# Will this change to a Trainium2 kernel pass its check?

The kernel runs 3 model parts in a row (ditl, santa, persimmon) on the 8 cores of one Trainium2 chip. It is written with Tile and Bass and kept as a source tree under src/, which a build step joins into one file. The check builds it, runs it in the instruction-level simulator with the race detector on, and compares the outputs with a reference. The source before the change passes.

## The change

~~~diff
--- a/src/common/consts.py
+++ b/src/common/consts.py
@@ -1,5 +1,5 @@
 from concourse import mybir
-from src.common.types import ADD, AX, BF16, F32, KB, P
+from src.common.types import ADD, AX, BF16, F32, KB, P, POW
 TABLE = {
     "ident": ([P, P], BF16, 0),
     "ones": ([P, P], BF16, 256),
@@ -15,6 +15,7 @@
     "first8": ([P, 8], BF16, 3488),
     "stack": ([P, 64], BF16, 3520),
     "pairs": ([48, 24], F32, 3648),
+    "unused": ([P, 1], F32, 3776),
     "parity": ([48, 2], F32, 3744),
 }
 NEG = -(2.0**100)
@@ -38,6 +39,10 @@
         nc.gpsimd.memset(mask[:], 0.0)
         pick(out=mask[:], in_=mask[:], pattern=[[step, P]], compare_op=ge, fill=NEG, base=0, channel_multiplier=-step)
     nc.gpsimd.memset(c.fold[:], 0.0)
+    ready_pool(env)
+def ready_pool(env, rows=slice(0, P)):
+    c = env.consts
+    env.nc.gpsimd.tensor_tensor(out=c.unused[rows], in0=c.ones32[rows, 0:1], in1=c.minus_half[rows], op=POW)
 def build_sums(env):
     nc, c = env.nc, env.consts
     add = lambda out, in_: nc.vector.tensor_reduce(out=out, in_=in_, axis=AX, op=ADD)
--- a/src/ditl/layer.py
+++ b/src/ditl/layer.py
@@ -65,7 +65,7 @@
         warm.up(env, 4, 7)
         mod.columns(env, m, 1, 1)
         mod.gate(env, m, 0, 0)
-        warm.up(env, 5, 7)
+        warm.up(env, 8, 7)
 def feed_forward_half(env, load_next):
     m = env.ditl
     out.run(env, m)
--- a/src/persimmon/layer.py
+++ b/src/persimmon/layer.py
@@ -1,4 +1,4 @@
-from src.common import exchange
+from src.common import consts, exchange
 from src.persimmon import keys, ln, out, plan, prepare, proj, scores, softmax, values, weights
 from src.persimmon import rotate as turns
 def load(env):
@@ -6,6 +6,7 @@
     prepare.load(env, m)
 def coefficients(env):
     prepare.coefficients(env, env.persimmon)
+    consts.ready_pool(env, ln.ROWS)
 def turn_keys(env):
     keys.turn(env, env.persimmon)
 def load_projection(env, i):
--- a/src/santa/layer.py
+++ b/src/santa/layer.py
@@ -38,7 +38,7 @@
         attention.run(env, m)
         for g, mix in ((1, m.mix1), (0, m.mix0)):
             exchange.scatter(cc, 3, m.mixes[:, :, :, 64 * g : 64 * g + 48], mix[:], "R p h (S i) -> S p R h i", wait=g == 0, acquire=m.mixes[:])
-    warm.up(env, 32, 3)
+    warm.up(env, 16, 3)
     at = {name: env.pack_b.at[name][0] for name in env.pack_b.at}
     with tc.collective(replica_groups=ALL, shared_outs=[env.y0_all[:, :, :], m.h2s1[:]], sems=2) as cc:
         ditl.finish(env, cc, 1)
~~~

## Review

The change adds a tile named unused, two extra Pool power operations and new warm-up counts. This read of src/common/consts.py is to find out where the table places each constant, which engine fills ones32 and minus_half, and in what order.

~~~text
$ cat -n src/common/consts.py | sed -n '1,80p'
1	from concourse import mybir
2	from src.common.types import ADD, AX, BF16, F32, KB, P
3	TABLE = {
4	    "ident": ([P, P], BF16, 0),
5	    "ones": ([P, P], BF16, 256),
6	    "blocks": ([P, 4, P], BF16, 512),
7	    "causal": ([P, P], BF16, 1536),
8	    "causal_t": ([P, P], BF16, 1792),
9	    "ident32": ([P, P], F32, 2048),
10	    "ones32": ([P, P], F32, 2560),
11	    "minus_half": ([P, 1], F32, 3072),
12	    "sixteen": ([P, 16], F32, 3104),
13	    "fold": ([P, 3, 48], BF16, 3168),
14	    "eight": ([P, 8], F32, 3456),
15	    "first8": ([P, 8], BF16, 3488),
16	    "stack": ([P, 64], BF16, 3520),
17	    "pairs": ([48, 24], F32, 3648),
18	    "parity": ([48, 2], F32, 3744),
19	}
20	NEG = -(2.0**100)
21	def build(env):
22	    nc, c = env.nc, env.arena.table("const", TABLE)
23	    env.consts = c
24	    pick, eq = nc.gpsimd.affine_select, mybir.AluOpType.is_equal
25	    nc.gpsimd.memset(c.ones32[:], 1.0)
26	    pick(out=c.ident32[:], in_=c.ones32[:], pattern=[[-1, P]], compare_op=eq, fill=0.0, base=0, channel_multiplier=1)
27	    nc.gpsimd.memset(c.ones[:], 1.0)
28	    pick(out=c.ident[:], in_=c.ones[:], pattern=[[-1, P]], compare_op=eq, fill=0.0, base=0, channel_multiplier=1)
29	    nc.gpsimd.memset(c.minus_half[:], -0.5)
30	    return c
31	def build_rest(env):
32	    nc, c = env.nc, env.consts
33	    pick, eq, ge = nc.gpsimd.affine_select, mybir.AluOpType.is_equal, mybir.AluOpType.is_ge
34	    for b in range(4):
35	        for lo in (0, 64):
36	            pick(out=c.blocks[lo : lo + 64, b, :], in_=c.ones[lo : lo + 64, :], pattern=[[0, P]], compare_op=eq, fill=0.0, base=-b, channel_multiplier=1)
37	    for mask, step in ((c.causal, 1), (c.causal_t, -1)):
38	        nc.gpsimd.memset(mask[:], 0.0)
39	        pick(out=mask[:], in_=mask[:], pattern=[[step, P]], compare_op=ge, fill=NEG, base=0, channel_multiplier=-step)
40	    nc.gpsimd.memset(c.fold[:], 0.0)
41	def build_sums(env):
42	    nc, c = env.nc, env.consts
43	    add = lambda out, in_: nc.vector.tensor_reduce(out=out, in_=in_, axis=AX, op=ADD)
44	    add(c.sixteen[:], c.ident32[:].rearrange("p (r i) -> p i r", i=16))
45	    for t in range(3):
46	        nc.vector.tensor_copy(c.fold[:, t, 16 * t : 16 * t + 16], c.sixteen[:])
47	    add(c.eight[:], c.ident32[:].rearrange("p (r i) -> p r i", i=16))
48	    nc.vector.tensor_copy(c.first8[:], c.ident[:, 0:128:16])
49	    for lo in (0, 64):
50	        nc.vector.tensor_copy(c.stack[lo : lo + 64, :], c.ident[lo : lo + 64, lo : lo + 64])
51	    add(c.pairs[:], c.ident32[0:48, 0:48].rearrange("p (g b) -> p g b", b=2))
52	    add(c.parity[:], c.ident32[0:48, 0:48].rearrange("p (g b) -> p b g", b=2))
~~~

Constants fill bytes 3744 to 3751 with parity and unused begins at 3776; ones32 and minus_half are filled by Pool memsets in build. Where is POW defined, and who uses it, the arena table, warm.up and the consts functions?

~~~text
$ grep -rnE 'POW|arena\.table|\.table\(|def table|warm\.up|consts\.build|coefficients\(|build_rest|build_sums|\.pow\b|ROWS|minus_half' src
src/ditl/layer.py:22:    m = env.ditl = env.arena.table("a", plan.TABLE)
src/ditl/layer.py:27:        c = consts.build(env)
src/ditl/layer.py:33:        consts.build_rest(env)
src/ditl/layer.py:43:        consts.build_sums(env)
src/ditl/layer.py:44:        warm.up(env, 5, 7)
src/ditl/layer.py:61:        warm.up(env, 8, 7)
src/ditl/layer.py:65:        warm.up(env, 4, 7)
src/ditl/layer.py:68:        warm.up(env, 5, 7)
src/ditl/layer.py:73:    warm.up(env, 5, 7)
src/ditl/ln.py:7:    ready = norm.normalise(nc, s, m.xn[:], norm.chunks(x), m.work, 2, cfg.EPS, c.minus_half)
src/ditl/ln.py:24:        s.free(s.dve, m.x, m.xn, m.work, c.minus_half)
src/ditl/ln.py:26:        s.free(s.pool, m.work, c.minus_half)
src/ditl/out.py:36:        s.free(s.pool, m.work, c.minus_half)
src/common/norm.py:1:from src.common.types import ADD, BF16, MUL, POW, SUB
src/common/norm.py:4:def normalise(nc, s, out, x, work, groups, eps, minus_half, rows=slice(0, 128)):
src/common/norm.py:12:    n = s.pool.up(nc.gpsimd.tensor_tensor(out=r, in0=w[:, at + 2 : at + 3], in1=minus_half[rows], op=POW))
src/common/arena.py:18:    def table(self, layer, rows):
src/common/consts.py:11:    "minus_half": ([P, 1], F32, 3072),
src/common/consts.py:22:    nc, c = env.nc, env.arena.table("const", TABLE)
src/common/consts.py:29:    nc.gpsimd.memset(c.minus_half[:], -0.5)
src/common/consts.py:31:def build_rest(env):
src/common/consts.py:41:def build_sums(env):
src/common/types.py:8:POW = mybir.AluOpType.pow
src/santa/layer.py:8:    env.santa = env.arena.table("b", plan.TABLE)
src/santa/layer.py:19:        warm.up(env, 6, 7)
src/santa/layer.py:35:        warm.up(env, 12, 3)
src/santa/layer.py:41:    warm.up(env, 32, 3)
src/santa/layer.py:48:    persimmon.coefficients(env)
src/santa/layer.py:51:    warm.up(env, 8, 5)
src/santa/ln.py:12:        ready = norm.normalise(nc, s, m.xn[:], norm.chunks(x), m.work, 2, cfg.EPS, c.minus_half)[-1]
src/santa/ln.py:20:        s.free(s.dve, x, m.xn, m.work, m.xt, c.minus_half, *a.banks(0))
src/santa/ln.py:23:        s.free(s.pool, m.work, c.minus_half)
src/santa/ln.py:26:    ready = norm.normalise(nc, s, m.xn2[:], norm.chunks(m.x1), m.work, 4, cfg.EPS, c.minus_half)
src/santa/out.py:29:        s.free(s.pool, m.work, c.minus_half)
src/persimmon/layer.py:5:    m = env.persimmon = env.arena.table("c", plan.TABLE)
src/persimmon/layer.py:7:def coefficients(env):
src/persimmon/layer.py:8:    prepare.coefficients(env, env.persimmon)
src/persimmon/ln.py:5:ROWS = slice(64, 112)
src/persimmon/ln.py:9:        n = norm.normalise(nc, s, m.xn[ROWS], [part[ROWS] for part in x], m.work, 4, cfg.EPS, c.minus_half, ROWS)[-1]
src/persimmon/ln.py:13:            last = nc.tensor.transpose(ps[:, k * 48 : (k + 1) * 48], m.xn[ROWS, k:2048:16], c.ident[ROWS, ROWS])
(45 lines in all)
~~~

The placement of the const table is not yet seen. Which files does src hold?

~~~text
$ wc -l src/*
    1 src/NAME
  206 src/build.py
   28 src/common/arena.py
    6 src/common/bias.py
   15 src/common/columns.py
   52 src/common/consts.py
    9 src/common/env.py
   36 src/common/exchange.py
   18 src/common/groups.py
   26 src/common/norm.py
   26 src/common/section.py
   37 src/common/stream.py
   17 src/common/tokens.py
   14 src/common/types.py
    8 src/common/warm.py
    8 src/common/weights.py
   58 src/ditl/attention.py
    6 src/ditl/config.py
   41 src/ditl/ffn.py
   90 src/ditl/layer.py
   38 src/ditl/ln.py
   56 src/ditl/mod.py
   36 src/ditl/out.py
   70 src/ditl/pipeline.py
   42 src/ditl/plan.py
   49 src/ditl/qkv.py
   21 src/ditl/weights.py
   23 src/main.py
    6 src/persimmon/config.py
   22 src/persimmon/keys.py
   45 src/persimmon/layer.py
   22 src/persimmon/ln.py
   15 src/persimmon/out.py
   40 src/persimmon/plan.py
   25 src/persimmon/prepare.py
   21 src/persimmon/proj.py
   51 src/persimmon/rotate.py
   22 src/persimmon/scores.py
   25 src/persimmon/softmax.py
   48 src/persimmon/values.py
   13 src/persimmon/weights.py
   68 src/santa/attention.py
    6 src/santa/config.py
   61 src/santa/ffn.py
   39 src/santa/fold.py
  131 src/santa/layer.py
   37 src/santa/ln.py
   42 src/santa/out.py
   45 src/santa/plan.py
   54 src/santa/qkv.py
   14 src/santa/weights.py
   10 src/schedule.py
 1899 total
~~~

POW stands at line 8 of src/common/types.py, and src/common/norm.py line 12 uses the same operation on minus_half. Arena placement is in src/common/arena.py: where do the bytes of the const table begin and end?

~~~text
$ cat -n src/common/arena.py | sed -n '1,28p'
1	from src.common.types import F32, KB, P
2	SLAB = 207 * KB
3	BANK = 512
4	class Arena:
5	    def __init__(self, nc, stack):
6	        self.nc = nc
7	        self.base = -(-nc.sbuf_base // 32) * 32
8	        self.slab = stack.enter_context(nc.sbuf_tensor("slab", [P, SLAB // 4], F32))
9	        assert nc.sbuf_base == self.base + SLAB
10	        pairs = [nc.alloc_psum_tensor(f"pair{i}", [P, 2, BANK], F32) for i in range(2)]
11	        self.psum = [pairs[0], pairs[0], pairs[1], pairs[1], *(nc.alloc_psum_tensor(f"bank{i}", [P, 1, BANK], F32) for i in range(4, 8))]
12	    def place(self, name, shape, dtype, at):
13	        size = 4 if dtype == F32 else 2
14	        for d in shape[1:]:
15	            size *= d
16	        assert at % 32 == 0 and at + size <= SLAB, (name, at, size)
17	        return self.nc.alloc_sbuf_tensor_at(name, list(shape), dtype, offset=self.base + at)
18	    def table(self, layer, rows):
19	        out = Table()
20	        for name, (shape, dtype, at) in rows.items():
21	            setattr(out, name, self.place(f"{layer}_{name}", shape, dtype, at))
22	        return out
23	    def bank(self, i, n=1):
24	        return self.psum[i][:, :, :] if n == 2 else self.psum[i][:, i % 2 if i < 4 else 0, :]
25	    def banks(self, *which):
26	        return list({id(self.psum[i]): self.psum[i] for i in which}.values())
27	class Table:
28	    pass
~~~

This look at src/santa/layer.py: what stands before and after the changed warm-up at line 41 and the coefficients call at line 48?

~~~text
$ cat -n src/santa/layer.py | sed -n '1,80p'
1	from src.common import exchange, warm
2	from src.common.types import ALL
3	from src.ditl import layer as ditl
4	from src.persimmon import layer as persimmon
5	from src.persimmon import weights as persimmon_weights
6	from src.santa import attention, ffn, fold, ln, out, plan, qkv, weights
7	def load(env):
8	    env.santa = env.arena.table("b", plan.TABLE)
9	    env.pack_b = fold.load(env, env.santa)
10	    env.nc.vector.memset(env.santa.mixes[:], 0.0)
11	def early(env):
12	    nc, m = env.nc, env.santa
13	    env.pack_b.turn(nc, env.arena.bank(3), env.consts.ident)
14	    fold.bias(env, m)
15	    weights.out(env, range(4))
16	def attention_half(env):
17	    tc, m, x = env.tc, env.santa, env.ditl.y
18	    with tc.collective(replica_groups=ALL, shared_outs=[m.xs0[:], m.xs1[:], m.kvs[:], m.mixes[:]], sems=4) as cc:
19	        warm.up(env, 6, 7)
20	        ln.first(env, m, x)
21	        env.pack_b.out(env.nc, m.cols[:], "b_q", "b_m")
22	        fold.bias_out(env, m)
23	        exchange.gather(cc, 0, m.xs1[:], m.xt[:, 1], "R p k i -> S p R k i")
24	        qkv.keys_values(env, m)
25	        exchange.gather(cc, 2, m.kvs[:], m.kv[:], "R p k t -> S p R k t")
26	        exchange.gather(cc, 1, m.xs0[:], m.xt[:, 0], "R p k i -> S p R k i")
27	        env.stream.hold()
28	        weights.out(env, range(4, 8))
29	        weights.up(env, (0, 1))
30	        out.load(env, m)
31	        persimmon.load(env)
32	        env.stream.hold()
33	        weights.up(env, (2, 3))
34	        persimmon_weights.keys(env)
35	        warm.up(env, 12, 3)
36	        qkv.queries(env, m)
37	        qkv.order(env, m)
38	        attention.run(env, m)
39	        for g, mix in ((1, m.mix1), (0, m.mix0)):
40	            exchange.scatter(cc, 3, m.mixes[:, :, :, 64 * g : 64 * g + 48], mix[:], "R p h (S i) -> S p R h i", wait=g == 0, acquire=m.mixes[:])
41	    warm.up(env, 32, 3)
42	    at = {name: env.pack_b.at[name][0] for name in env.pack_b.at}
43	    with tc.collective(replica_groups=ALL, shared_outs=[env.y0_all[:, :, :], m.h2s1[:]], sems=2) as cc:
44	        ditl.finish(env, cc, 1)
45	        out.run(env, m, x, (at["g_m"], at["b_m"]))
46	        exchange.gather(cc, 0, m.h2s1[:], m.h2[:, 1], "R p k i -> S p R k i")
47	    env.b_up = at["b_up"]
48	    persimmon.coefficients(env)
49	    persimmon.turn_keys(env)
50	    out.add_bias(env, m)
51	    warm.up(env, 8, 5)
52	def down(env, cc, slot, g, nb):
53	    m = env.santa
54	    part = ffn.down(env, m, g, nb)
55	    exchange.scatter(cc, slot, getattr(m, f"z{nb}")[:], part[:], "R (S i) t f -> S (R i) t f", i=16)
56	def add_up(env, cc, slot, g, nb, which):
57	    m, dst = env.santa, env.y1[g][nb]
58	    y = ffn.add_up(env, m, g, nb, which, env.persimmon.work if g else None)
59	    exchange.to_core_0(env, cc, slot, [dst[r] for r in range(8)], y, dst)
60	def store(env, g, nb):
61	    cols = slice(nb * 512, (nb + 1) * 512)
62	    with exchange.on_core_0(env):
63	        env.nc.sync.dma_start(out=env.outs[1][384 * g : 384 * g + 384, cols].rearrange("(r i) f -> r i f", i=48), in_=env.y1[g][nb])
64	def block_1(env):
65	    tc, m, stream = env.tc, env.santa, env.stream
66	    stream.hold()
67	    weights.down(env)
68	    landing = [m.h2s0[:], m.z0[:], m.z1[:], m.z2[:], m.z3[:], env.y1[1][0:2]]
69	    with tc.collective(replica_groups=ALL, shared_outs=landing, sems=7) as cc:
70	        for part in range(4):
71	            ffn.up(env, m, 1, part, env.b_up, hold_pool=part == 0)
72	            stream.pause()
73	            if part == 0:
74	                exchange.gather(cc, 6, m.h2s0[:], m.h2[:, 0], "R p k i -> S p R k i")
75	        ditl.store(env, (0,))
76	        for nb in range(4):
77	            down(env, cc, nb, 1, nb)
78	            stream.pause()
79	            if nb == 0:
80	                ditl.store(env, (2,))
~~~

This look at src/common/warm.py: which PSUM bank and semaphores do warm-up products use, and does a count depend on the first argument?

~~~text
$ cat -n src/common/warm.py | sed -n '1,8p'
1	from src.common.section import section
2	def up(env, n, bank, which=0):
3	    nc, c, ps = env.nc, env.consts, env.arena.bank(bank)
4	    with section(env, "warm", which) as s:
5	        for _ in range(n):
6	            last = nc.tensor.matmul(ps, c.ones[:], c.blocks[:].rearrange("p b f -> p (b f)"), start=True, stop=True)
7	        s.pe.up(last)
8	        s.free(s.pe, c.ones, c.blocks, *env.arena.banks(bank))
~~~

Arena tables lay tensors at fixed offsets without an overlap test (lines 12 to 22), and warm-up reads blocks and writes one bank inside a section. Does a ditl tile cover byte 3776?

~~~text
$ cat -n src/ditl/plan.py | sed -n '1,42p'
1	from src.common.types import BF16, F32, KB
2	A = 4 * KB
3	TABLE = {
4	    "x": ([128, 1024], BF16, A),
5	    "x1": ([128, 1024], F32, A + 2 * KB),
6	    "xn": ([128, 1024], BF16, A + 6 * KB),
7	    "work": ([128, 64], F32, A + 8 * KB),
8	    "own": ([128, 32], F32, A + 8 * KB + 256),
9	    "cond": ([1, 128], BF16, A + 40 * KB),
10	    "th": ([1, 128], F32, A + 41 * KB),
11	    "srow": ([1, 128], BF16, A + 42 * KB),
12	    "sc": ([128, 1], BF16, A + 8 * KB + 448),
13	    "cols": ([128, 48], F32, A + 8 * KB + 480),
14	    "bmod": ([128, 96], F32, A + 8 * KB + 672),
15	    "rows": ([96, 128], BF16, A + 9 * KB + 32),
16	    "part0": ([16, 128], BF16, A + 9 * KB + 288),
17	    "part1": ([32, 128], BF16, A + 9 * KB + 544),
18	    "y": ([128, 1024], BF16, A + 10 * KB),
19	    "pt": ([128, 2, 8, 512], BF16, A + 12 * KB),
20	    "hid": ([128, 32, 128], BF16, A + 28 * KB),
21	    "h": ([128, 8, 128], BF16, A + 28 * KB),
22	    "qo": ([128, 8, 128], BF16, A + 30 * KB),
23	    "ko": ([128, 8, 128], BF16, A + 32 * KB),
24	    "vo": ([128, 8, 128], BF16, A + 34 * KB),
25	    "brow": ([128, 1024], BF16, A + 76 * KB),
26	    "q": ([128, 2, 2, 8, 64], BF16, A + 44 * KB),
27	    "k": ([128, 2, 8, 128], BF16, A + 48 * KB),
28	    "v": ([128, 8, 2, 65], BF16, A + 52 * KB),
29	    "mw": ([128, 4, 128], BF16, A + 54 * KB + 256),
30	    "mixq": ([128, 8, 128], BF16, A + 55 * KB + 256),
31	    "rec": ([128, 4, 4], F32, A + 57 * KB + 256),
32	    "mix0": ([128, 512], BF16, A + 58 * KB),
33	    "mix1": ([128, 512], BF16, A + 59 * KB),
34	    "mixes": ([128, 8, 2, 64], BF16, A + 60 * KB),
35	    "h2": ([128, 8, 128], BF16, A + 62 * KB),
36	    "gate0": ([128, 1024], F32, A + 68 * KB),
37	    "gate1": ([128, 1024], F32, A + 72 * KB),
38	    "tmp": ([128, 1024], F32, A + 80 * KB),
39	    "z0": ([8, 2048], BF16, A + 84 * KB),
40	    "z1": ([8, 4096], BF16, A + 88 * KB),
41	    "bgate": ([1, 2, 1024], BF16, A + 96 * KB),
42	}
~~~

This look at src/santa/plan.py: does a santa tile cover byte 3776?

~~~text
$ cat -n src/santa/plan.py | sed -n '1,45p'
1	from src.common.types import BF16, F32, KB
2	A = 4 * KB
3	T = A + 196 * KB
4	TABLE = {
5	    "wf": ([128, 8, 512], BF16, A + 44 * KB),
6	    "ga": ([128, 2, 2, 8], BF16, A + 58 * KB + 512),
7	    "ga32": ([128, 2, 2, 8], F32, A + 58 * KB + 576),
8	    "fold": ([128, 2, 256], F32, A + 59 * KB),
9	    "rows": ([44, 128], BF16, A + 96 * KB),
10	    "cols": ([128, 44], F32, T + 6688),
11	    "bias": ([128, 4], F32, T + 6880),
12	    "work": ([128, 64], F32, A + 8 * KB),
13	    "brow": ([128, 1024], BF16, A),
14	    "xn": ([128, 1024], BF16, A + 6 * KB),
15	    "xt": ([128, 2, 8, 48], BF16, A + 40 * KB),
16	    "xs0": ([128, 8, 8, 48], BF16, A + 12 * KB),
17	    "xs1": ([128, 8, 8, 48], BF16, A + 18 * KB),
18	    "kv": ([128, 2, 96], BF16, A + 42 * KB),
19	    "kvs": ([128, 8, 2, 96], BF16, A + 24 * KB),
20	    "q": ([128, 2, 768], BF16, A + 28 * KB),
21	    "kt": ([128, 768], BF16, A + 31 * KB),
22	    "vt": ([128, 768], BF16, A + 32 * KB + 512),
23	    "v": ([128, 6, 128], BF16, A + 34 * KB),
24	    "mixes": ([128, 8, 2, 128], BF16, A + 36 * KB),
25	    "p": ([128, 3, 768], BF16, A + 44 * KB),
26	    "pt": ([128, 2, 768], BF16, A + 49 * KB),
27	    "mixq": ([128, 2, 128], BF16, A + 52 * KB),
28	    "nm": ([128, 12], F32, A + 52 * KB + 512),
29	    "sums": ([128, 12], F32, A + 52 * KB + 576),
30	    "rec": ([128, 12], F32, A + 52 * KB + 640),
31	    "mix0": ([128, 2, 384], BF16, A + 64 * KB),
32	    "mix1": ([128, 2, 384], BF16, A + 65 * KB + 512),
33	    "x1": ([128, 2048], F32, A + 12 * KB),
34	    "xn2": ([128, 2048], BF16, A + 20 * KB),
35	    "h2": ([128, 2, 16, 48], BF16, A + 24 * KB),
36	    "h2s1": ([128, 8, 16, 48], BF16, A + 40 * KB),
37	    "h2s0": ([128, 8, 16, 48], BF16, A + 52 * KB),
38	    "hid0": ([128, 8, 384], BF16, A + 28 * KB),
39	    "hid1": ([128, 8, 384], BF16, A + 34 * KB),
40	    "part0": ([128, 3, 512], BF16, A + 20 * KB),
41	    "part1": ([128, 3, 512], BF16, A + 23 * KB),
42	    "part2": ([128, 3, 512], BF16, A),
43	    **{f"z{i}": ([128, 3, 512], BF16, A + (64 + 3 * i) * KB) for i in range(4)},
44	    **{f"y{i}": ([128, 512], BF16, A + (4 + i) * KB) for i in range(4)},
45	}
~~~

This look at src/persimmon/plan.py: does a persimmon tile cover byte 3776?

~~~text
$ cat -n src/persimmon/plan.py | sed -n '1,40p'
1	from src.common.types import BF16, F32, KB
2	A = 4 * KB
3	T = A + 196 * KB
4	TABLE = {
5	    "xn": ([128, 2048], BF16, A + 34 * KB),
6	    "h": ([128, 16, 48], BF16, A + 38 * KB),
7	    "hs": ([128, 16, 48], BF16, A + 40 * KB),
8	    "t": ([128, 768], F32, A),
9	    "qkv": ([48, 3, 4, 64], F32, A),
10	    "qd": ([48, 4, 2, 64], BF16, A + 3 * KB),
11	    "v": ([48, 4, 64], BF16, A + 39 * KB + 512),
12	    "rot": ([48, 2, 4, 64], F32, A + 26 * KB),
13	    "t2": ([48, 2, 4, 64], F32, A + 10 * KB),
14	    "sel": ([128, 192, 8], F32, A + 40 * KB),
15	    "px": ([128, 24, 9, 8], BF16, A + 46 * KB),
16	    "rec": ([128, 192], F32, A + 50 * KB),
17	    "u": ([128, 192], BF16, A + 51 * KB),
18	    "vp": ([64, 192], F32, A + 34 * KB),
19	    "mixes": ([128, 8, 2, 48], BF16, A + 36 * KB + 512),
20	    "ys": ([48, 8, 256], BF16, A),
21	    "bias": ([48, 3, 256], BF16, T),
22	    "base": ([48, 256], F32, T + 1536),
23	    "xr": ([48, 256], BF16, T + 2560),
24	    "bo": ([48, 256], BF16, T + 3072),
25	    "y": ([48, 256], BF16, T + 2560),
26	    "qm": ([128, 24, 2, 8], BF16, T + 4096),
27	    "s9": ([128, 24, 9], F32, T + 4864),
28	    "p9": ([128, 24, 9], BF16, T + 5728),
29	    "e9": ([128, 24, 9], F32, A + 34 * KB + 768),
30	    "small": ([128, 4, 32], F32, A + 35 * KB + 608),
31	    "mix": ([128, 2, 48], BF16, A + 9 * KB + 256),
32	    "gb": ([128, 2, 16], BF16, A + 9 * KB + 448),
33	    "gains": ([48, 2, 64], BF16, A + 9 * KB + 512),
34	    "angle": ([48, 2, 16], BF16, A + 9 * KB + 768),
35	    "cf": ([48, 2, 64], F32, T + 3584),
36	    "sf": ([48, 2, 32], F32, A + 8 * KB + 512),
37	    "work": ([128, 32], F32, A + 8 * KB + 768),
38	    "ss": ([48, 24], F32, A + 9 * KB),
39	    "newc": ([48, 2, 4, 16], F32, T + 6176),
40	}
~~~

Plans begin at 4 KB, above byte 3780, so the three tables leave 3776 free; weight tiles are placed by src/common/stream.py. This look at that file: where are weight tiles placed, and which waits stand in the weight queue?

~~~text
$ cat -n src/common/stream.py | sed -n '1,37p'
1	from src.common.types import BF16, KB
2	SLOT = 8 * KB
3	SLOTS = 12
4	RING = 104 * KB
5	CACHE = 80 * KB
6	class Stream:
7	    def __init__(self, env):
8	        self.env, self.loads = env, {}
9	        self.sems = [env.tc.alloc_semaphore(f"slot{i}") for i in range(SLOTS + 3)]
10	        self.gate, self.held, self.opened, self.passed = env.tc.alloc_semaphore("gate"), 0, 0, 0
11	        self.paused = env.tc.alloc_semaphore("paused")
12	    def hold(self):
13	        self.held += 1
14	    def pause(self):
15	        self.held += 1
16	        self.passed = self.held
17	        with self.env.tc.tile_critical(name="pause", done={(self.paused, 1): []}):
18	            self.env.nc.sync.wait_ge(self.gate, self.held)
19	            self.env.nc.sync.nop().then_inc(self.paused, 1)
20	    def go(self, engine):
21	        self.opened += 1
22	        engine.nop().then_inc(self.gate, 1)
23	    def load(self, name, shape, srcs, slot):
24	        at = RING + slot * SLOT if slot < SLOTS else CACHE + (slot - SLOTS) * SLOT
25	        t = self.env.arena.place(f"w_{name}", shape, BF16, at)
26	        parts, done, sem = srcs(t), {}, self.sems[slot]
27	        with self.env.tc.tile_critical(name=f"load_{name}", done=done):
28	            if self.passed < self.held:
29	                self.passed = self.held
30	                self.env.nc.sync.wait_ge(self.gate, self.held)
31	            for view, src in parts:
32	                self.env.nc.sync.dma_start(out=view, in_=src).then_inc(sem, 16)
33	            done[(sem, 16 * len(parts))] = [t[:]]
34	        self.loads[name] = t
35	        return t
36	    def get(self, name):
37	        return self.loads[name]
~~~

Weight slots begin at 80 KB and 104 KB (src/common/stream.py 4, 5, 24), above byte 3780. This look at src/main.py: how is the context opened?

~~~text
$ cat -n src/main.py | sed -n '1,23p'
1	from contextlib import ExitStack
2	from concourse import mybir
3	from src.common.arena import Arena
4	from src.common.env import Env
5	from src.common.stream import Stream
6	from src import schedule
7	EIGHT = ("core_a", "core_b", "hbm")
8	def input_shard_spec():
9	    return {
10	        "ditl_w_mod": (EIGHT, None), "ditl_cond": (None, EIGHT),
11	        "santa_w_q": (None, EIGHT), "santa_b_q": (EIGHT,),
12	        "santa_w_up": (None, EIGHT), "santa_b_up": (EIGHT,), "santa_w_down": (EIGHT, None),
13	        **{f"persimmon_w_{n}": (None, EIGHT) for n in "qkvo"}, **{f"persimmon_b_{n}": (EIGHT,) for n in "qkvo"},
14	        "persimmon_k_past": (None, EIGHT, None, None), "persimmon_v_past": (None, EIGHT, None, None),
15	    }
16	def tile_stack_ditl_santa_persimmon_kernel(tc, ins, outs):
17	    nc, engines = tc.nc, mybir.EngineType
18	    with ExitStack() as stack:
19	        env = Env(tc, ins, outs, Arena(nc, stack))
20	        stack.enter_context(tc.manual_schedule(engines={engines.PE, engines.DVE, engines.Pool, engines.SP}))
21	        env.pid = nc.partition_id([engines.SP, engines.Activation])
22	        env.stream = Stream(env)
23	        schedule.run(env)
~~~

src/main.py line 20 keeps traced order on PE, DVE, Pool and SP, so the Pool additions cannot pass each other. This look at src/santa/ffn.py: what does hold_pool do to the Pool queue that follows the new power?

~~~text
$ cat -n src/santa/ffn.py | sed -n '1,61p'
1	from src.common.groups import Groups
2	from src.common.section import section
3	from src.common.types import ACT, ADD
4	from src.santa import config as cfg
5	def up(env, m, g, part, bias, hold_pool=False):
6	    nc, a, h2s, hid = env.nc, env.arena, (m.h2s0, m.h2s1)[g], (m.hid0, m.hid1)[g]
7	    ws = [env.stream.get(f"b_up{j}") for j in range(4)]
8	    with section(env, f"b_up{g}{part}", part % 2) as s:
9	        groups = Groups(env, s, (4, 5))
10	        for n in (2 * part, 2 * part + 1):
11	            def matmuls(bank):
12	                for k in range(cfg.KT):
13	                    last = nc.tensor.matmul(bank[:, 0:384], ws[k // 4][:, k % 4, n * 128 : (n + 1) * 128], h2s[:, :, k, :], start=k == 0, stop=k == cfg.KT - 1)
14	                return last
15	            out = hid[:, n, :].rearrange("p (t s i) -> p s t i", t=3, s=8)
16	            gelu = lambda bank: [nc.scalar.activation(out, bank[:, 0:384].rearrange("p (s t i) -> p s t i", s=8, t=3), ACT.Gelu_apprx_tanh, bias=m.cols[:, bias + n : bias + n + 1])]
17	            groups.run(matmuls, (nc.scalar, s.act, gelu))
18	            if hold_pool and n == 0:
19	                nc.gpsimd.wait_ge(s.pe.sem, s.pe.n)
20	                env.stream.go(nc.tensor)
21	            s.free(s.pe, a.psum[4 + n % 2])
22	            s.free(s.act, a.psum[4 + n % 2])
23	        if g == 0 and part == 3:
24	            nc.scalar.preload_act_table(ACT.Exp)
25	        env.stream.go(nc.tensor)
26	        s.free(s.pe, h2s, *ws)
27	        s.free(s.act, hid, m.cols)
28	def down(env, m, g, nb):
29	    nc, a, hid = env.nc, env.arena, (m.hid0, m.hid1)[g]
30	    part = (m.part0, m.part1, m.part2, m.part0)[nb] if g else (m.part0, m.part1)[nb % 2]
31	    ws = [env.stream.get(f"b_down{j}") for j in range(4)]
32	    with section(env, f"b_down{g}{nb}", nb % 2) as s:
33	        groups = Groups(env, s, (6, 7) if nb % 2 == 0 else (7, 6))
34	        for t in range(3):
35	            def matmuls(bank):
36	                for k in range(cfg.HID):
37	                    last = nc.tensor.matmul(bank, hid[:, k, t * 128 : (t + 1) * 128], ws[k // 2][:, k % 2, nb * 512 : (nb + 1) * 512], start=k == 0, stop=k == cfg.HID - 1)
38	                return last
39	            groups.run(matmuls, (nc.scalar, s.act, lambda bank: [nc.scalar.copy(part[:, t, :], bank)]))
40	            s.free(s.pe, a.psum[groups.banks[t % 2]])
41	            s.free(s.act, a.psum[groups.banks[t % 2]])
42	        env.stream.go(nc.tensor)
43	        s.free(s.pe, hid, *ws)
44	        s.free(s.act, part)
45	    return part
46	def add_up(env, m, g, nb, which, stats=None):
47	    nc, a, fold, rows = env.nc, env.arena, env.consts.fold, slice(64 * g, 64 * g + 48)
48	    z, ps, cols = getattr(m, f"z{nb}"), env.arena.bank(4 + nb % 2), slice(nb * 512, (nb + 1) * 512)
49	    y = getattr(m, f"y{nb}")
50	    with section(env, f"b_sum{g}{nb}", which) as s:
51	        for t in range(3):
52	            last = nc.tensor.matmul(ps[rows], fold[:, t, :], z[:, t, :], start=t == 0, stop=t == 2)
53	        nc.vector.wait_ge(s.pe.sem, s.pe.up(last))
54	        n = s.dve.up(nc.vector.tensor_tensor(out=y[rows], in0=ps[rows], in1=m.x1[rows, cols], op=ADD))
55	        if stats is not None:
56	            nc.vector.wait_ge(s.dve.sem, n)
57	            s.dve.up(nc.vector.bn_stats(out=stats[rows, 6 * nb : 6 * nb + 6], in_=y[rows]))
58	            s.free(s.dve, stats)
59	        s.free(s.pe, z, fold, *a.banks(4 + nb % 2))
60	        s.free(s.dve, y, m.x1, *a.banks(4 + nb % 2))
61	    return y[rows]
~~~

The persimmon norm uses minus_half over rows 64 to 112 on Pool (src/persimmon/ln.py 5 and 9, src/common/norm.py 12), so the reads of ready_pool find the same form. The order on ACT, which main.py line 20 leaves to the scheduler, stays open with a small weight.

## Verdict

1. The change adds a constant named unused, a Pool power at the end of build_rest and of persimmon coefficients, and alters two warm-up counts (5 to 8, 32 to 16).
2. Memory: unused takes bytes 3776 to 3779. Parity ends at 3752, pairs at 3744, the three layer tables start at 4 KB and the stream at 80 KB, so no shared bytes were found. 3776 is a multiple of 32, as place requires.
3. Reads: Pool itself fills ones32 and minus_half in build (consts.py 25, 29), ahead in the traced Pool order (main.py 20). Both new powers stand outside sections. Rows 64 to 112 match the power of norm.py 12 as persimmon/ln.py 9 calls it.
4. Semaphores: the powers increment no kernel semaphore. warm.up increments PE once whatever n is (warm.py 5 to 7). Its matmuls write a bank that it frees.
5. Queues: the new powers await nothing later. The Pool wait in ffn.py 19 awaits PE and follows them; the stream gates there are opened on PE.
6. Values: one to the power -0.5 is finite, and the shown code reads unused nowhere.
7. Open: ACT is not in the manual schedule, so changed estimates may reorder it. This likely costs only time. The risk that weighs most is this one, and it likely comes out harmless.

Forecast: passes.

## The check

~~~text
tile_stack_ditl_santa_persimmon.py: 50 modules, 1750 lines
Relative error of output 0 in the simulator: 2.339e-03
Relative error of output 1 in the simulator: 4.615e-03
Relative error of output 2 in the simulator: 4.877e-03
1 passed
~~~

## What the pass rests on

The check passed with output errors of 2.339e-03, 4.615e-03 and 4.877e-03, so the open ACT order did no harm visible there. The next patch moves the result tile of the added power onto minus_half: does the check report a read of minus_half that finds bytes of unused?

The byte offset 3776 of unused in src/common/consts.py keeps the result of ready_pool off every constant that later code reads; Arena.place asserts alignment and the end of the slab, not overlap. At 3072 the first power, at the end of build_rest, replaces the -0.5 of minus_half by 1.0 in the same bytes. No race is expected. The next Pool power that reads minus_half, likely in a_ln2 of src/ditl/out.py through norm.py line 12, should find bytes last written through const_unused.

~~~diff
--- a/src/common/consts.py
+++ b/src/common/consts.py
@@ -15,7 +15,7 @@
     "first8": ([P, 8], BF16, 3488),
     "stack": ([P, 64], BF16, 3520),
     "pairs": ([48, 24], F32, 3648),
-    "unused": ([P, 1], F32, 3776),
+    "unused": ([P, 1], F32, 3072),
     "parity": ([48, 2], F32, 3744),
 }
 NEG = -(2.0**100)
~~~

Bad read: the build should complete, and the simulator should stop at a Pool power at src/common/norm.py line 12 whose read of const_minus_half is potentially conflicting with const_unused; likely no RaceCondition and no deadlock is reported.

~~~text
tile_stack_ditl_santa_persimmon.py: 50 modules, 1750 lines
E   concourse.bass_interp.WorkerFailure: Worker process crashed during simulation: 1 (exit code 1), 2 (exit code 1), 3 (exit code 1), 4 (exit code 1), 5 (exit code 1), 6 (exit code 1), 7 (exit code 1), 8 (exit code 1)
E   Worker 1 raised RuntimeError: Attempt to read data for sbuf tensor timed_kernel/const_minus_half_175 (id: 56) accessed memory that's potentially conflicting with
E     - timed_kernel/const_unused_182 (debug: Some(OpDebugInfo(OpDebugInfoData { op_name: None, tensorizer_id: None, filename: Some("tile_stack_ditl_santa_persimmon.py"), lineno: Some(35), bass_funcname: Some("common_arena__Arena.place"), kernel_name: Some("test_tile_stack_ditl_santa_persimmon:timed_kernel"), 
E    [len(self.mem_ids) = 195]
E   caused by RuntimeError: in instruction I-1215: OpDebugInfo(OpDebugInfoData { op_name: None, tensorizer_id: None, filename: Some("tile_stack_ditl_santa_persimmon.py"), lineno: Some(416), bass_funcname: Some("common_norm__normalise"), kernel_name: Some("test_tile_stack_ditl_santa_persimmon:timed_kernel"), 
E   (The other workers' errors are in this exception's `raised`, and on stderr.)
1 failed
~~~

## Why

The added Pool powers of ready_pool in src/common/consts.py read ones32 and minus_half and write their result to the tile unused at offset 3776, past parity, which ends at 3752, and below the layer tables, which begin at 4 KB. The changed kernel passed with that placement. With unused moved to 3072, the offset of minus_half, all eight workers crashed; worker 1 reported that an instruction from normalise in src/common/norm.py read const_minus_half on bytes potentially conflicting with const_unused. The runs do not isolate the second power in src/persimmon/layer.py or the two changed warm-up counts. In these runs, the later reads of minus_half held where no other constant was placed on its bytes, and failed where the result tile of a power was placed on them.

Read before the verdict: src/common/consts.py:1-80, src/common/arena.py:1-28, src/santa/layer.py:1-80, src/common/warm.py:1-8, src/ditl/plan.py:1-42, src/santa/plan.py:1-45, src/persimmon/plan.py:1-40, src/common/stream.py:1-37, src/main.py:1-23, src/santa/ffn.py:1-61.
